# Will this change to a Trainium2 kernel pass its check?

The kernel runs 3 model parts in a row (bertl, mixerl, mpt1b) on the 8 cores of one Trainium2 chip. It is written with Tile and Bass and kept as a source tree under src/, which a build step joins into one file. The check builds it, runs it in the instruction-level simulator with the race detector on, and compares the outputs with a reference. The source before the change passes.

## The change

~~~diff
--- a/src/bertl/attention.py
+++ b/src/bertl/attention.py
@@ -10,20 +10,21 @@
     k.free[7] = s.dve.mark(nc.vector.tensor_copy(out=a["cols0"][:], in_=out))
     s.act.wait(k.free[7])
     s.dve.wait(k.free[7])
-def idle(k, n):
+def idle(k, n, bank):
     a = k.a
+    rhs = a["ones"][:].unsqueeze(1).broadcast_to([128, 2, 128])
     for _ in range(n):
-        rhs = a["ones"][:].unsqueeze(1).broadcast_to([128, 4, 128])
-        k.nc.tensor.matmul(a.bank(6).rearrange("p (a b) -> p a b", a=4), lhsT=a["ones"][:], rhs=rhs, start=True, stop=True)
+        k.nc.tensor.matmul(a.bank(bank)[:, :256].rearrange("p (a b) -> p a b", a=2), lhsT=a["ones"][:], rhs=rhs, start=True, stop=True)
 def project(k):
     flips = lambda tiles, dve: chain(*(inproj.flip_tile(k, j, dve) for j in tiles))
-    for j in range(5):
+    for j in range(3):
         run(inproj.flip_tile(k, j))
-        idle(k, 2 if j < 3 else 0)
+        idle(k, 2 if j < 2 else 0, 6)
     columns(k)
-    run(inproj.queries_keys(k, 0, 0, dve=True))
-    run(flips((5,), True))
-    run(inproj.queries_keys(k, 0, 320, dve=True))
+    for c0, w, j in ((0, "wq", 3), (0, "wk", 4), (320, "wq", 5), (320, "wk", None)):
+        run(inproj.project(k, w, 0, c0, 320, dve=True))
+        if j is not None:
+            run(inproj.flip_tile(k, j))
     other = scores.both(k, 0, ((0, 4), (4, 1)))
     weave(flips((6, 7, 8, 9), False), other)
     scores.rows(k) if k.rows_due else None
@@ -45,6 +46,9 @@
         steps, own = probs.pipeline(k, (0, 1, 2), late), residual.own(k)
         for i in steps:
             run(own, 1 if i in (7, 12) else 0)
+            if i == 9:
+                s.pe.wait(k.free[5])
+                idle(k, 6, 5)
         s.ends(s.dve.last(), a["mixA"])
         k.max_banks = (6, 7, 0, 1, 2, 3, 4, 5, 0, 1)
         run(scores.maxima(k, 1, 1, 4))
--- a/src/bertl/inproj.py
+++ b/src/bertl/inproj.py
@@ -47,9 +47,6 @@
         k.free[i].append(line.mark(inst))
         k.qk_ready.setdefault((b, h), []).append(k.free[i][-1])
     yield
-def queries_keys(k, b, c0, dve=False):
-    for w in ("wq", "wk"):
-        yield from project(k, w, b, c0, 320, dve)
 def values(k, b):
     nc, a, s = k.nc, k.a, k.s
     for t0, n in ((0, 4), (4, 1)):
--- a/src/bertl/loads.py
+++ b/src/bertl/loads.py
@@ -8,7 +8,7 @@
     k.stream.load(k.a[vecs], loads, queue)
 def head(k):
     a, ins, load = k.a, k.ins, k.stream.load
-    for name in ("x0", "x1", "x2", "x3", "wq", "x4", "wk", "vecs0", "x5", "x6", "x7", "x8", "x9", "wv"):
+    for name in ("x0", "x1", "x2", "vecs0", "wq", "x3", "wk", "x4", "x5", "x6", "x7", "x8", "x9", "wv"):
         if name == "vecs0":
             vectors(k, name, VECS, k.nc.scalar)
             continue
--- a/src/common/stream.py
+++ b/src/common/stream.py
@@ -1,7 +1,7 @@
 HEAD, DRIP = 12, 2
 class Stream:
     def __init__(self, k):
-        self.k, self.n, self.ring, self.waiting = k, 0, None, []
+        self.k, self.n, self.ring, self.waiting, self.unseen = k, 0, None, [], []
         self.rings = {n: [k.tc.alloc_semaphore(f"load{n}_{i}") for i in range(n)] for n in (HEAD, DRIP)}
         self.turns = dict.fromkeys(self.rings, 0)
         self.soft = k.tc.alloc_semaphore("load_soft")
@@ -15,6 +15,7 @@
         return [(at + i) % ring for i in range(n)]
     def load(self, tensor, parts, queue=None):
         k = self.k
+        self.unseen.append(tensor)
         sem = self.soft if queue is k.nc.gpsimd else self.rings[self.ring][self._next(self.ring)[0]]
         self.n += 1
         with k.tc.tile_critical(name=f"load{self.n}", done={(sem, 16 * len(parts)): [tensor[:]]}):
@@ -31,6 +32,7 @@
         return [(tensor[:, i : i + step, :], rows[:, i : i + step, :]) for i in range(0, kt, step)]
     def weight(self, tensor, src, c0=0):
         k, ring, pieces = self.k, self.rings[self.ring], self._pieces(tensor, src, c0)
+        self.unseen.append(tensor)
         counts, done = [0] * len(ring), {}
         self.n += 1
         with k.tc.tile_critical(name=f"load{self.n}", done=done):
@@ -42,6 +44,10 @@
             done.update({(ring[r], c): [tensor[:]] for r, c in enumerate(counts) if c})
     def row(self, tensor, src):
         self.load(tensor, [(tensor[:], src[:].unsqueeze(0).broadcast_to(list(tensor.shape)))])
+    def settle(self):
+        pool = self.k.nc.gpsimd
+        pool.keepalive_nop([pool.lower_ap(t[:]) for t in self.unseen])
+        self.unseen = []
     def later(self, src, *columns):
         for tensor, c0 in columns:
             self.waiting += [(tensor, *piece) for piece in self._pieces(tensor, src, c0)]
--- a/src/schedule.py
+++ b/src/schedule.py
@@ -32,6 +32,7 @@
         consts.matrices(k)
         bertl_loads.value_bias(k)
         bertl_loads.own_rows(k)
+        k.stream.unseen = []
         bertl_loads.rest(k)
         bertl_loads.vectors(k, "vecs1", mixerl.VECS)
         mixerl_loads.weights(k)
@@ -54,7 +55,8 @@
     with Link(k, "attention", 4, [a[n][:] for n in ("recvA", "recvB", "allxA0", "allxA1")]) as link:
         group_a(k)
         link.scatter(a["recvA"][:], a["mixA"][:], "R p S t -> S p R t")
-        warm(k, 10, 0)
+        k.stream.settle()
+        warm(k, 8, 3)
         outproj.project_a(k)
         group_b(k, lambda k: outproj.flip(k, "A"))
         first = link.gather(a["allxA0"][:], a["x1TA"][:, 0], "R p k t -> S p R k t", hold=None)
~~~

## Review

Nothing has been read yet. The change touches src/bertl/attention.py, src/bertl/inproj.py, src/bertl/loads.py, src/common/stream.py and src/schedule.py. The schedule holds the order of loads and links. Where do unseen and settle fall in it?

~~~text
$ cat -n src/schedule.py | sed -n '1,80p'
1	from itertools import islice
2	from src.bertl import config as bertl
3	from src.bertl import loads as bertl_loads
4	from src.bertl import outproj, residual, secondnorm
5	from src.bertl import plan as bertl_plan
6	from src.bertl.attention import group_a, group_b
7	from src.common import consts, mlp, plan, rows, stream
8	from src.common.arena import Arena, plan_of
9	from src.common.ctx import BF, Ctx
10	from src.common.exchange import Link
11	from src.common.output import copy_out, rows_out, send_piece, store_pieces
12	from src.common.section import Sems
13	from src.common.warm import warm
14	from src.mixerl import channelnorm, finish, tokenmix, tokennorm
15	from src.mixerl import config as mixerl
16	from src.mixerl import loads as mixerl_loads
17	from src.mixerl import plan as mixerl_plan
18	from src.mpt1b import config as mpt1b
19	from src.mpt1b import finish as mpt1b_finish
20	from src.mpt1b import fold, norm
21	from src.mpt1b import loads as mpt1b_loads
22	from src.mpt1b import plan as mpt1b_plan
23	def run(tc, ins, outs):
24	    k = Ctx(tc, ins, outs)
25	    k.a = Arena(tc.nc, plan_of([plan.PLAN, bertl_plan.PLAN, mixerl_plan.PLAN, mpt1b_plan.PLAN]))
26	    k.sems, k.stream = Sems(tc), stream.Stream(k)
27	    k.every = [tc.nc.dram_tensor(f"every{i}", list(o.shape), BF) for i, o in enumerate(outs)]
28	    with tc.manual_schedule():
29	        tc.nc.scalar.preload_act_table_set("natural_log_exp_and_others")
30	        bertl_loads.head(k)
31	        rows.table(k)
32	        consts.matrices(k)
33	        bertl_loads.value_bias(k)
34	        bertl_loads.own_rows(k)
35	        bertl_loads.rest(k)
36	        bertl_loads.vectors(k, "vecs1", mixerl.VECS)
37	        mixerl_loads.weights(k)
38	        k.pid = tc.nc.sync.partition_id()
39	        first_link(k)
40	        second_link(k)
41	        third_link(k)
42	        fourth_link(k)
43	def up(k, w, x, hid, m, layer):
44	    k.stream.drip()
45	    cols, col = ("cols0", bertl.COL["b_up"]) if layer == "bertl" else ("cols1", mixerl.COL["b_c0up"])
46	    mlp.up(k, k.a[w], k.a[x], k.a[hid], m, k.a[cols], col)
47	def down(k, w, hid, j, part):
48	    k.stream.drip()
49	    mlp.down(k, k.a[w], k.a[hid], j, k.a[part])
50	def send_part(k, link, dst, src):
51	    link.scatter(k.a[dst][:], k.a[src][:], "R (S q) n -> S (R q) n", S=8)
52	def first_link(k):
53	    a = k.a
54	    with Link(k, "attention", 4, [a[n][:] for n in ("recvA", "recvB", "allxA0", "allxA1")]) as link:
55	        group_a(k)
56	        link.scatter(a["recvA"][:], a["mixA"][:], "R p S t -> S p R t")
57	        warm(k, 10, 0)
58	        outproj.project_a(k)
59	        group_b(k, lambda k: outproj.flip(k, "A"))
60	        first = link.gather(a["allxA0"][:], a["x1TA"][:, 0], "R p k t -> S p R k t", hold=None)
61	        link.scatter(a["recvB"][:], a["mixB"][:], "R p S t -> S p R t")
62	        k.nc.scalar.preload_act_table_set("gelu_apprx_tanh_and_others")
63	        consts.columns(k, "vecs1", "cols1", 6)
64	        residual.keep(k, "A")
65	        warm(k, 20, 0)
66	        link.landed(first)
67	        link.gather(a["allxA1"][:], a["x1TA"][:, 1], "R p k t -> S p R k t", hold=True)
68	        for m in range(3):
69	            up(k, "wu", "allxA0", "hidA0", m, "bertl")
70	        outproj.project_b(k)
71	        up(k, "wu", "allxA0", "hidA0", 3, "bertl")
72	def second_link(k):
73	    a = k.a
74	    outs = [a[n][:] for n in ("allxB", *(f"rp{j}" for j in range(6)), "ht", "ot")]
75	    with Link(k, "tokens", 10, [*outs, k.every[0][0:768, :]]) as link:
76	        mpt1b_loads.up(k)
77	        for j in range(6):
78	            for m in range(2 * j, 2 * j + 2) if j < 2 else ():
79	                up(k, "wu", "allxA1", "hidA1", m, "bertl")
80	            if j == 1:
~~~

The schedule of src/schedule.py is being read alongside. The attention file holds idle and project; the change adds a use of bank 5 by idle, which already wrote bank 6. Which waits and frees stand around the changed matmuls?

~~~text
$ cat -n src/bertl/attention.py | sed -n '1,70p'
1	from itertools import chain
2	from src.bertl import inproj, probs, residual, scores
3	from src.common.order import run, weave
4	from src.common.section import Section
5	FLIP_AT = 3
6	def columns(k):
7	    nc, a, s = k.nc, k.a, k.s
8	    out = a.bank(7)[:, :22]
9	    s.dve.wait(s.pe.mark(nc.tensor.matmul(out, lhsT=a["vecs0"][:], rhs=a["ident"][:22, :22], start=True, stop=True)))
10	    k.free[7] = s.dve.mark(nc.vector.tensor_copy(out=a["cols0"][:], in_=out))
11	    s.act.wait(k.free[7])
12	    s.dve.wait(k.free[7])
13	def idle(k, n):
14	    a = k.a
15	    for _ in range(n):
16	        rhs = a["ones"][:].unsqueeze(1).broadcast_to([128, 4, 128])
17	        k.nc.tensor.matmul(a.bank(6).rearrange("p (a b) -> p a b", a=4), lhsT=a["ones"][:], rhs=rhs, start=True, stop=True)
18	def project(k):
19	    flips = lambda tiles, dve: chain(*(inproj.flip_tile(k, j, dve) for j in tiles))
20	    for j in range(5):
21	        run(inproj.flip_tile(k, j))
22	        idle(k, 2 if j < 3 else 0)
23	    columns(k)
24	    run(inproj.queries_keys(k, 0, 0, dve=True))
25	    run(flips((5,), True))
26	    run(inproj.queries_keys(k, 0, 320, dve=True))
27	    other = scores.both(k, 0, ((0, 4), (4, 1)))
28	    weave(flips((6, 7, 8, 9), False), other)
29	    scores.rows(k) if k.rows_due else None
30	    weave(chain(inproj.project(k, "wq", 1, 0, 128), inproj.project(k, "wk", 1, 0, 320)), other)
31	    run(other)
32	    run(inproj.project(k, "wk", 1, 320, 320, dve=True))
33	    while k.rows_due:
34	        scores.rows(k)
35	    k.max_banks = (6, 7, 2, 3)
36	    other = scores.both(k, 1, ((0, 1),))
37	    weave(inproj.values(k, 0), other)
38	    scores.rows(k)
39	    run(inproj.values(k, 1))
40	def group_a(k):
41	    a = k.a
42	    with Section(k, "attention") as s:
43	        project(k)
44	        late = inproj.project(k, "wq", 1, 128, 512, dve=True, bank=6, stops=(1, 3, 4, 5, 6))
45	        steps, own = probs.pipeline(k, (0, 1, 2), late), residual.own(k)
46	        for i in steps:
47	            run(own, 1 if i in (7, 12) else 0)
48	        s.ends(s.dve.last(), a["mixA"])
49	        k.max_banks = (6, 7, 0, 1, 2, 3, 4, 5, 0, 1)
50	        run(scores.maxima(k, 1, 1, 4))
51	        run(own)
52	        names = [f"x{j}" for j in range(10)] + [f"p{i}" for i in range(4)]
53	        names += ["xT0", "xT1", "ident", "ones", "wq", "wk", "wv", "vecs0", "cols0", "q0", "q1", "k0", "k1", "v", "bv", "nm", "part", "neg", "ls", "rec"]
54	        leave(k, names)
55	def leave(k, names):
56	    a, s = k.a, k.s
57	    for line in (s.pe, s.act, s.dve):
58	        if line.last():
59	            s.ends(line.last(), *(a[n] for n in names))
60	    for bank in range(8):
61	        for mark in k.free[bank] if isinstance(k.free[bank], list) else [k.free[bank]]:
62	            if mark:
63	                s.ends(mark, a.pairs[bank // 2])
64	def group_b(k, flip):
65	    with Section(k, "group_b") as s:
66	        for i in probs.pipeline(k, (3,)):
67	            if i == FLIP_AT:
68	                flip(k)
69	        s.ends(s.dve.last(), k.a["mixB"])
70	        leave(k, ["ident", "q0", "q1", "k0", "k1", "v", "ls", "rec", *(f"p{i}" for i in range(4))])
~~~

The change also touches src/common/stream.py. Which semaphores does it rotate over?

~~~text
$ cat -n src/common/stream.py | sed -n '1,58p'
1	HEAD, DRIP = 12, 2
2	class Stream:
3	    def __init__(self, k):
4	        self.k, self.n, self.ring, self.waiting = k, 0, None, []
5	        self.rings = {n: [k.tc.alloc_semaphore(f"load{n}_{i}") for i in range(n)] for n in (HEAD, DRIP)}
6	        self.turns = dict.fromkeys(self.rings, 0)
7	        self.soft = k.tc.alloc_semaphore("load_soft")
8	        self.gate_sem, self.gates = k.tc.alloc_semaphore("gate"), 0
9	        self.use(HEAD)
10	    def use(self, ring):
11	        self.ring = ring
12	    def _next(self, ring, n=1):
13	        at = self.turns[ring]
14	        self.turns[ring] += n
15	        return [(at + i) % ring for i in range(n)]
16	    def load(self, tensor, parts, queue=None):
17	        k = self.k
18	        sem = self.soft if queue is k.nc.gpsimd else self.rings[self.ring][self._next(self.ring)[0]]
19	        self.n += 1
20	        with k.tc.tile_critical(name=f"load{self.n}", done={(sem, 16 * len(parts)): [tensor[:]]}):
21	            for out, src in parts:
22	                (queue or k.nc.sync).dma_start(out=out, in_=src).then_inc(sem, 16)
23	    def indirect(self, tensors, start):
24	        self.n += 1
25	        with self.k.tc.tile_critical(name=f"load{self.n}", done={(self.soft, 16): [t[:] for t in tensors]}):
26	            start().then_inc(self.soft, 16)
27	    def _pieces(self, tensor, src, c0):
28	        kt, m = tensor.shape[1], tensor.shape[2]
29	        rows = src[:, c0 : c0 + m].rearrange("(k p) m -> p k m", p=128)
30	        step = max(1, 1024 // m)
31	        return [(tensor[:, i : i + step, :], rows[:, i : i + step, :]) for i in range(0, kt, step)]
32	    def weight(self, tensor, src, c0=0):
33	        k, ring, pieces = self.k, self.rings[self.ring], self._pieces(tensor, src, c0)
34	        counts, done = [0] * len(ring), {}
35	        self.n += 1
36	        with k.tc.tile_critical(name=f"load{self.n}", done=done):
37	            for r, (out, rows) in zip(self._next(self.ring, len(pieces)), pieces):
38	                if counts[r]:
39	                    k.nc.sync.wait_ge(ring[r], counts[r])
40	                k.nc.sync.dma_start(out=out, in_=rows).then_inc(ring[r], 16)
41	                counts[r] += 16
42	            done.update({(ring[r], c): [tensor[:]] for r, c in enumerate(counts) if c})
43	    def row(self, tensor, src):
44	        self.load(tensor, [(tensor[:], src[:].unsqueeze(0).broadcast_to(list(tensor.shape)))])
45	    def later(self, src, *columns):
46	        for tensor, c0 in columns:
47	            self.waiting += [(tensor, *piece) for piece in self._pieces(tensor, src, c0)]
48	    def drip(self, n=1):
49	        k = self.k
50	        for tensor, out, src in self.waiting[:n]:
51	            sem = self.rings[DRIP][self._next(DRIP)[0]]
52	            self.n += 1
53	            self.gates += 1
54	            with k.tc.tile_critical(name=f"load{self.n}", done={(sem, 16): [tensor[:]]}):
55	                k.nc.tensor.nop().then_inc(self.gate_sem, 1)
56	                k.nc.sync.wait_ge(self.gate_sem, self.gates)
57	                k.nc.sync.dma_start(out=out, in_=src).then_inc(sem, 16)
58	        del self.waiting[:n]
~~~

stream.py shows that load, except on the gpsimd queue, gives a ring semaphore by turn over 12 names, and that weight takes one turn for each piece. Which queue do the loads of head use, and what follows them?

~~~text
$ cat -n src/bertl/loads.py | sed -n '1,34p'
1	from src.bertl.config import GROUPS, VECS
2	from src.common import rows
3	def vectors(k, vecs, parts, queue=None):
4	    loads, at = [], 0
5	    for name, n in parts:
6	        loads.append((k.a[vecs][at : at + n, :], k.ins[name][:].rearrange("(n p) -> n p", p=128)))
7	        at += n
8	    k.stream.load(k.a[vecs], loads, queue)
9	def head(k):
10	    a, ins, load = k.a, k.ins, k.stream.load
11	    for name in ("x0", "x1", "x2", "x3", "wq", "x4", "wk", "vecs0", "x5", "x6", "x7", "x8", "x9", "wv"):
12	        if name == "vecs0":
13	            vectors(k, name, VECS, k.nc.scalar)
14	            continue
15	        if name[0] == "x":
16	            j = int(name[1:])
17	            src = ins["bertl_x"][j * 128 : (j + 1) * 128, :]
18	        else:
19	            src = ins["bertl_w_" + name[1]][:, :].rearrange("(p k) m -> p k m", k=8)
20	        load(a[name], [(a[name][:], src)])
21	def value_bias(k):
22	    k.stream.load(k.a["bv"], [(k.a["bv"][0:1, :], k.ins["bertl_b_v"][:].unsqueeze(0))], k.nc.gpsimd)
23	def own_rows(k):
24	    rows.own(k, k.ins["bertl_x"], *((k.a["xo" + g], tiles[0], len(tiles)) for g, (tiles, _) in GROUPS.items()))
25	def rest(k):
26	    a, ins, stream = k.a, k.ins, k.stream
27	    stream.row(a["r_bo"], ins["bertl_b_o"])
28	    stream.weight(a["wo"], ins["bertl_w_o"])
29	    for n, src in (("ba", "b_a"), ("bd", "b_down"), ("ga", "g_a")):
30	        stream.row(a["r_" + n], ins["bertl_" + src])
31	    stream.weight(a["wu"], ins["bertl_w_up"])
32	    stream.weight(a["wd"], ins["bertl_w_down"])
33	    for n, src in (("gm", "g_m"), ("bm", "b_m")):
34	        stream.row(a["r_" + n], ins["bertl_" + src])
~~~

attention.py shows idle writing bank 6 without a wait and group_a running late projections with bank=6. The changed project order calls inproj.project and flip_tile directly. Which banks and waits do these two use?

~~~text
$ cat -n src/bertl/inproj.py | sed -n '1,72p'
1	from src.bertl.config import COL
2	from src.common.ctx import ACT, ALU
3	def flip_tile(k, j, dve=True):
4	    nc, a, s = k.nc, k.a, k.s
5	    x, out = a[f"x{j}"], a[f"xT{j // 5}"]
6	    c = slice(j % 5 * 128, (j % 5 + 1) * 128)
7	    k.xt_ready[j] = []
8	    for half in range(2):
9	        i = 2 * (j % 2) + half
10	        bank = a.bank(i)
11	        s.pe.wait(k.free[i])
12	        for n in range(4):
13	            f = 4 * half + n
14	            mm = nc.tensor.matmul(bank[:, n * 128 : (n + 1) * 128], lhsT=x[:, f::8], rhs=a["ident"][:], start=True, stop=True)
15	        full = s.pe.mark(mm)
16	        src, dst = bank.rearrange("p (n t) -> p n t", n=4), out[:, 4 * half : 4 * half + 4, c]
17	        if half and dve:
18	            s.dve.wait(full)
19	            k.free[i] = s.dve.mark(nc.vector.tensor_copy(out=dst, in_=src))
20	        else:
21	            s.act.wait(full)
22	            k.free[i] = s.act.mark(nc.scalar.copy(out=dst, in_=src))
23	        k.xt_ready[j].append(k.free[i])
24	        yield
25	def turn(k):
26	    k.turns += 1
27	    return 4 + k.turns % 2
28	def project(k, w, b, c0, n, dve=False, bank=None, stops=(2, 5)):
29	    nc, a, s = k.nc, k.a, k.s
30	    cols, i = slice(b * 640 + c0, b * 640 + c0 + n), turn(k) if bank is None else bank
31	    bank = a.bank(i)[:, :n]
32	    s.pe.wait(k.free[i], *(k.xt_ready[5 * b + j] for j in range(c0 // 128, (c0 + n + 127) // 128)))
33	    for f in range(8):
34	        mm = nc.tensor.matmul(bank, lhsT=a[w][:, f, :], rhs=a[f"xT{b}"][:, f, c0 : c0 + n], start=f == 0, stop=f == 7)
35	        if f in stops:
36	            yield
37	    full, k.free[i] = s.pe.mark(mm), []
38	    for h in range(2):
39	        hp = slice(64 * h, 64 * h + 64)
40	        col = a["cols0"][hp, COL["b_" + w[1]] : COL["b_" + w[1]] + 1]
41	        line = s.dve if h and dve else s.act
42	        line.wait(full)
43	        if h and dve:
44	            inst = nc.vector.tensor_scalar(out=a[w[1] + "1"][hp, cols], in0=bank[hp], scalar1=col, scalar2=None, op0=ALU.add)
45	        else:
46	            inst = nc.scalar.activation(out=a[f"{w[1]}{h}"][hp, cols], in_=bank[hp], func=ACT.Identity, bias=col)
47	        k.free[i].append(line.mark(inst))
48	        k.qk_ready.setdefault((b, h), []).append(k.free[i][-1])
49	    yield
50	def queries_keys(k, b, c0, dve=False):
51	    for w in ("wq", "wk"):
52	        yield from project(k, w, b, c0, 320, dve)
53	def values(k, b):
54	    nc, a, s = k.nc, k.a, k.s
55	    for t0, n in ((0, 4), (4, 1)):
56	        i = turn(k)
57	        bank = a.bank(i)
58	        s.pe.wait(k.free[i], *(m for j in range(5) for m in k.xt_ready[5 * b + j]))
59	        for t in range(n):
60	            for f in range(8):
61	                lhsT = a[f"xT{b}"][:, f, (t0 + t) * 128 : (t0 + t + 1) * 128]
62	                out = bank[:, t * 128 : (t + 1) * 128]
63	                nc.tensor.matmul(out, lhsT=lhsT, rhs=a["wv"][:, f, :], start=f == 0, stop=False)
64	            mm = nc.tensor.matmul(out, lhsT=a["ones"][:], rhs=a["bv"][:], start=False, stop=True)
65	            if t < n - 1:
66	                yield
67	        s.act.wait(s.pe.mark(mm))
68	        src = bank[:, : n * 128].rearrange("p (t h e) -> p t h e", t=n, h=2)
69	        dst = a["v"][:, 5 * b + t0 : 5 * b + t0 + n, :].rearrange("p t (x e) -> p t x e", x=4)[:, :, 0:4:3, :]
70	        k.free[i] = s.act.mark(nc.scalar.copy(out=dst, in_=src))
71	        k.v_ready[b] = k.free[i]
72	        yield
~~~

attention.py iterates over probs.pipeline, and the change adds a wait on free[5] and six matmuls into bank 5 at step 9. Which banks does the pipeline write and read at that step?

~~~text
$ cat -n src/bertl/probs.py | sed -n '1,59p'
1	from src.common.ctx import ACT, ALU
2	from src.common.order import run
3	LAG = 2
4	CHUNKS = ((0, 0, 3, "A", 0, 1, 4), (0, 3, 2, "A", 3, 1, 6), (1, 0, 1, "A", 5, 0, 4), (1, 1, 4, "B", 0, 0, 4))
5	def score(k, c, r):
6	    nc, a, s = k.nc, k.a, k.s
7	    b, t0, n = CHUNKS[c][:3]
8	    w = n * 128
9	    cols = slice((5 * b + t0) * 128, (5 * b + t0 + n) * 128)
10	    keys = slice((5 * b + r) * 128, (5 * b + r + 1) * 128)
11	    i = k.pair_turn = (k.pair_turn + 1) % 2
12	    slot = k.p_turn = (k.p_turn + 1) % 4
13	    s.pe.wait(k.free[2 * i], k.free[2 * i + 1], *(k.row_ready[5 * b + t] for t in range(t0, t0 + n)))
14	    for h in range(2):
15	        mm = nc.tensor.matmul(a.pairs[i][:, h, :w], lhsT=a[f"k{h}"][:, keys], rhs=a[f"q{h}"][:, cols], start=True, stop=True)
16	    s.act.wait(s.pe.mark(mm), k.p_free[slot])
17	    e = s.act.mark(nc.scalar.activation(out=a[f"p{slot}"][:, :, :w], in_=a.pairs[i][:, :, :w], func=ACT.Exp, scale=0.125))
18	    k.free[2 * i] = k.free[2 * i + 1] = e
19	    return e, slot
20	def add(k, c, r, e, slot):
21	    nc, a, s = k.nc, k.a, k.s
22	    b, _, n, _, _, _, bank = CHUNKS[c]
23	    w = n * 128
24	    s.pe.wait(e, k.free[bank], k.free[bank + 1], k.v_ready[b])
25	    for h in range(2):
26	        lhsT = a["v"][:, 5 * b + r, 128 * h : 128 * h + 128]
27	        mm = nc.tensor.matmul(a.bank(bank + h)[:, :w], lhsT=lhsT, rhs=a[f"p{slot}"][:, h, :w], start=r == 0, stop=r == 4)
28	    k.p_free[slot] = k.summed = s.pe.mark(mm)
29	def divide(k, c):
30	    nc, a, s = k.nc, k.a, k.s
31	    _, _, n, group, m0, _, bank = CHUNKS[c]
32	    w = n * 128
33	    b0, b1, ls, rec = a.bank(bank)[:, :w], a.bank(bank + 1)[:, :w], a["ls"][:, :w], a["rec"][:, :w]
34	    s.act.wait(k.summed, k.rec_free)
35	    nc.scalar.activation(out=ls[0:64], in_=b0[64:128], func=ACT.Ln)
36	    s.act.wait(s.act.mark(nc.scalar.activation(out=ls[64:128], in_=b1[0:64], func=ACT.Ln)))
37	    e = s.act.mark(nc.scalar.activation(out=rec, in_=ls, func=ACT.Exp, scale=-1.0))
38	    view = "p (j s q) -> p j s q"
39	    out = a["mix" + group][:].rearrange("p s (j q) -> p j s q", q=16)[:, m0 : m0 + n]
40	    s.dve.wait(e)
41	    for h, src in enumerate((b0, b1)):
42	        hp = slice(64 * h, 64 * h + 64)
43	        i0, i1 = (x[hp].rearrange(view, s=8, q=16) for x in (src, rec))
44	        k.free[bank + h] = k.rec_free = s.dve.mark(nc.vector.tensor_tensor(out=out[hp], in0=i0, in1=i1, op=ALU.mult))
45	def pipeline(k, chunks, other=iter(())):
46	    steps = [(c, r) for c in chunks for r in range(5)]
47	    made, due = [], {}
48	    for i in range(len(steps) + LAG):
49	        if i < len(steps):
50	            made.append(score(k, *steps[i]))
51	        run(other, 1)
52	        if i >= LAG:
53	            c, r = steps[i - LAG]
54	            add(k, c, r, *made[i - LAG])
55	            if r == 4:
56	                due[min(i + CHUNKS[c][5], len(steps) + LAG - 1)] = c
57	        if i in due:
58	            divide(k, due[i])
59	        yield i
~~~

In probs.py chunks 0 and 2 own banks 4 and 5, and line 44 frees bank 5 at divide, due at step 7. Hazards named: bank 5 between two chunks, settle blocking the Pool queue or failing to build. What do the library lines say of keepalive_nop?

~~~text
$ grep -rnE 'keepalive_nop|def lower_ap' lib/concourse
(library or docs, not printed)
~~~

The source lines read so far place tiles through Arena. Which lines of arena.py place the tiles?

~~~text
$ grep -rnE . src/common/arena.py
1:from src.common.ctx import BF, F32, I32
2:BASE = 16512
3:SIZE = 212800
4:BYTES = {BF: 2, F32: 4, I32: 4}
5:def plan_of(layers):
6:    plan = {}
7:    for rows in layers:
8:        for name, row in rows.items():
9:            assert name not in plan, name
10:            plan[name] = row
11:    return plan
12:def check(plan):
13:    spans = []
14:    for name, (off, shape, dt, first, last) in plan.items():
15:        size = BYTES[dt]
16:        for n in shape[1:]:
17:            size *= n
18:        assert off % 32 == 0 and off + size <= SIZE, (name, off, size)
19:        spans.append((off, off + size, first, last, name))
20:    spans.sort()
21:    for i, (lo, hi, first, last, name) in enumerate(spans):
22:        for lo2, hi2, first2, last2, name2 in spans[i + 1 :]:
23:            if lo2 >= hi:
24:                break
25:            assert last < first2 or last2 < first, f"{name} [{lo}, {hi}) and {name2} [{lo2}, {hi2}) share bytes in one phase"
26:class Arena:
27:    def __init__(self, nc, plan):
28:        check(plan)
29:        self.nc, self.plan, self.placed = nc, plan, {}
30:        self.pairs = [nc.alloc_psum_tensor(f"pair{i}", [128, 2, 512], F32) for i in range(4)]
31:    def __getitem__(self, name):
32:        if name not in self.placed:
33:            off, shape, dt, _, _ = self.plan[name]
34:            self.placed[name] = self.nc.alloc_sbuf_tensor_at(name, list(shape), dt, offset=BASE + off)
35:        return self.placed[name]
36:    def bank(self, i):
37:        return self.pairs[i // 2][:, i % 2, :]
~~~

settle makes Pool wait for the loads of rest, vecs1 and the mixerl weights. Their places and lives are set by the plan files. What does src/bertl/plan.py say of each tile?

~~~text
$ grep -rnE . src/bertl/plan.py
1:from src.common.ctx import BF, F32
2:PLAN = {
3:    "part": (4384, (128, 10, 2, 2), F32, 0, 1),
4:    "bv": (4544, (128, 128), BF, 0, 0),
5:    "neg": (4800, (128, 10, 2), F32, 0, 0),
6:    "wo": (34816, (128, 8, 1024), BF, 0, 2),
7:    "hidB": (38912, (128, 4, 4, 128), BF, 3, 3),
8:    "wu": (51200, (128, 8, 512), BF, 0, 3),
9:    "wd": (59392, (128, 4, 1024), BF, 0, 3),
10:    "recvA": (86016, (128, 8, 96), BF, 0, 1),
11:    "recvB": (87552, (128, 8, 64), BF, 0, 2),
12:    "y0B": (86016, (64, 1024), BF, 4, 5),
13:    "allxA0": (88576, (128, 8, 8, 48), BF, 0, 2),
14:    "allxA1": (94720, (128, 8, 8, 48), BF, 0, 2),
15:    "allxB": (100864, (128, 8, 8, 64), BF, 0, 3),
16:    "xT0": (129536, (128, 8, 640), BF, 0, 0),
17:    "xT1": (139776, (128, 8, 640), BF, 0, 0),
18:    "s": (133632, (128, 1024), F32, 1, 3),
19:    "t": (137728, (128, 1024), F32, 1, 3),
20:    "s2": (141824, (128, 1024), F32, 1, 4),
21:    "x1TA": (145920, (128, 2, 8, 48), BF, 1, 1),
22:    "t2": (145920, (128, 1024), F32, 2, 4),
23:    "wq": (150016, (128, 8, 128), BF, 0, 0),
24:    "wk": (152064, (128, 8, 128), BF, 0, 0),
25:    "wv": (154112, (128, 8, 128), BF, 0, 0),
26:    "q0": (156160, (128, 1280), BF, 0, 1),
27:    "q1": (158720, (128, 1280), BF, 0, 1),
28:    "k0": (161280, (128, 1280), BF, 0, 1),
29:    "k1": (163840, (128, 1280), BF, 0, 1),
30:    "v": (168960, (128, 10, 256), BF, 0, 1),
31:    "nm": (174080, (128, 10, 128), BF, 0, 1),
32:    "mixA": (176640, (128, 8, 96), BF, 0, 1),
33:    "mixB": (178176, (128, 8, 64), BF, 0, 1),
34:    "xbA": (183808, (96, 1024), F32, 0, 1),
35:    "xbB": (187904, (64, 1024), F32, 0, 2),
36:    "xoA": (202240, (96, 1024), BF, 0, 1),
37:    "xoB": (204288, (64, 1024), BF, 0, 1),
38:    "nrmB": (192000, (64, 1024), BF, 1, 2),
39:    "nrmA": (196096, (96, 1024), BF, 1, 1),
40:    "r_bab": (198144, (96, 1024), F32, 0, 2),
(59 lines in all)
~~~

The mixerl files hold the mixerl loads made before the first link and the places of their tiles. Which tensors do the lines of src/mixerl named loads or plan load and place?

~~~text
$ grep -rnE 'stream\.|^ +\(?"|Place|PLAN|def |tile|vecs' src/mixerl
src/mixerl/config.py:4:    ("mixerl_b_tu0", 4), ("mixerl_b_td0", 6), ("mixerl_g_c0", 8), ("mixerl_b_c0", 8), ("mixerl_b_c0up", 4), ("mpt1b_g_m", 16),
src/mixerl/tokenmix.py:4:def up(k):
src/mixerl/tokenmix.py:16:def down(k):
src/mixerl/channelnorm.py:6:def norm(k):
src/mixerl/channelnorm.py:20:def flip(k):
src/mixerl/channelnorm.py:29:def keep(k):
src/mixerl/plan.py:2:PLAN = {
src/mixerl/plan.py:3:    "wtu": (6144, (128, 6, 512), BF, 0, 3),
src/mixerl/plan.py:4:    "wtd": (12288, (128, 4, 768), BF, 0, 3),
src/mixerl/plan.py:5:    "cwu": (18432, (128, 8, 512), BF, 0, 4),
src/mixerl/plan.py:6:    "cwd": (26624, (128, 4, 1024), BF, 0, 4),
src/mixerl/plan.py:7:    "r_gt": (79872, (96, 1024), BF, 0, 4),
src/mixerl/plan.py:8:    "r_bt": (81920, (96, 1024), BF, 0, 4),
src/mixerl/plan.py:9:    "r_bcd": (83968, (96, 1024), BF, 0, 4),
src/mixerl/plan.py:10:    "ht": (4544, (128, 6, 128), BF, 1, 3),
src/mixerl/plan.py:11:    "ot": (194048, (96, 1024), BF, 1, 3),
src/mixerl/plan.py:12:    "x1m": (183808, (96, 1024), F32, 3, 4),
src/mixerl/plan.py:13:    "h": (187904, (96, 1024), BF, 3, 3),
src/mixerl/plan.py:14:    "h1": (189952, (128, 4, 128), BF, 3, 3),
src/mixerl/plan.py:15:    "o2": (190976, (128, 6, 128), BF, 3, 3),
src/mixerl/plan.py:16:    "n1": (196096, (96, 1024), BF, 3, 3),
src/mixerl/plan.py:17:    "n1T0": (206848, (128, 8, 64), BF, 3, 4),
src/mixerl/plan.py:18:    "n1T1": (207872, (128, 8, 32), BF, 3, 4),
src/mixerl/plan.py:19:    "alln0": (88576, (128, 8, 8, 64), BF, 3, 4),
src/mixerl/plan.py:20:    "alln1": (96768, (128, 8, 8, 32), BF, 3, 4),
src/mixerl/plan.py:21:    "mhid0": (109056, (128, 4, 4, 128), BF, 4, 4),
src/mixerl/plan.py:22:    "mhid1": (113152, (128, 4, 2, 128), BF, 4, 4),
src/mixerl/plan.py:23:    "y1": (204800, (96, 1024), BF, 4, 5),
src/mixerl/plan.py:26:    PLAN[f"mpart{_j}"] = (115200 + 2048 * _j, (128, 1024), BF, 4, 4)
src/mixerl/plan.py:27:    PLAN[f"mrp{_j}"] = (_at, (128, 1024), BF, 4, 4)
src/mixerl/tokennorm.py:5:def norm(k):
src/mixerl/finish.py:4:def _add_up(k, part):
src/mixerl/finish.py:6:    tiles, rows, pair = PARTS[part]
src/mixerl/finish.py:9:        for j in tiles:
src/mixerl/finish.py:11:            mm = nc.tensor.matmul(bank, lhsT=a["selA"][:, j, rows], rhs=rhs, start=j == tiles[0], stop=j == tiles[-1])
src/mixerl/finish.py:13:    s.ends(marks[1], a["selA"], *(a[f"mrp{j}"] for j in tiles))
src/mixerl/finish.py:15:def finish(k, part, then=None):
src/mixerl/loads.py:1:def weights(k):
src/mixerl/loads.py:3:    stream.row(a["r_gt"], ins["mixerl_g_t0"])
src/mixerl/loads.py:4:    stream.row(a["r_bt"], ins["mixerl_b_t0"])
(42 lines in all)
~~~

The plan lines show wo, wu, wd and the mixerl weights with first phase 0, and arena.check refuses shared bytes in one phase. The library grep pointed to tile.py line 898, where the collective builds a keepalive. What do lines 850 to 925 do around it, and what pairs with settle?

~~~text
$ cat -n lib/concourse/tile.py | sed -n '850,925p'
(library or docs, not printed)
~~~

tile.py lines 895 to 899 show the collective building the same keepalive_nop from lowered access patterns, so the form of settle is one that the library knows. plan.py was cut after r_bab at line 40, so the places of r_bo, r_ba and the x tiles are unknown. Which bytes and phases do the remaining lines give them?

~~~text
$ cat -n src/bertl/plan.py | sed -n '40,59p'
40	    "r_bab": (198144, (96, 1024), F32, 0, 2),
41	    "x1TB": (202240, (128, 8, 64), BF, 2, 2),
42	    "hidA0": (203264, (128, 4, 3, 128), BF, 2, 2),
43	    "hidA1": (206336, (128, 4, 3, 128), BF, 2, 2),
44	    "y0A": (209408, (96, 1024), BF, 2, 4),
45	}
46	for _i, _n in enumerate(("bo", "ga", "ba", "gm", "bm", "bd")):
47	    PLAN["r_" + _n] = (67584 + 2048 * _i, (96, 1024), BF, 0, 4 if _n in ("gm", "bm") else 2)
48	for _i in range(4):
49	    PLAN[f"p{_i}"] = (109056 + 2048 * _i, (128, 2, 512), BF, 1, 1)
50	PLAN["ls"] = (117248, (128, 512), F32, 1, 1)
51	PLAN["rec"] = (119296, (128, 512), F32, 1, 1)
52	for _j in range(10):
53	    PLAN[f"x{_j}"] = (109056 + 2048 * _j, (128, 1024), BF, 0, 0)
54	for _j in range(6):
55	    PLAN[f"part{_j}"] = (109056 + 2048 * _j, (128, 1024), BF, 2, 3)
56	    PLAN[f"rp{_j}"] = (121344 + 2048 * _j, (128, 1024), BF, 1, 3)
57	for _j in range(4):
58	    PLAN[f"part{6 + _j}"] = (43008 + 2048 * _j, (128, 1024), BF, 3, 4)
59	    PLAN[f"rp{6 + _j}"] = (100864 + 2048 * _j, (128, 1024), BF, 4, 4)
~~~

plan.py lines 46 to 59 place r_bo and the others from phase 0, with later owners of the x bytes, on these lines, in phases 1 to 3. Does the changed kernel pass?

## Verdict

1. The change reorders head loads and projections, adds matmuls in bank 5 at step 9, moves the first warm to pair 3 and adds a Pool nop over the late loads.
2. Projections: inproj.py line 32 waits for xt_ready. Columns 0 to 319 need tiles 0 to 2, columns 320 to 639 tiles 2 to 4, all flipped before; cols0 is waited for in attention.py lines 11 and 12.
3. Bank 5: chunk 0 ends at step 6 and divides at 7 (CHUNKS, LAG 2). Vector marks free[5] after the ACT reads (probs.py lines 34 to 44), so the new wait covers both readers. The adds of chunk 2 start at step 12, behind idle on the tensor queue. The wait names an earlier mark, so no cycle.
4. The risk that weighs most is settle, which blocks Pool for all late loads. They are traced before the link, and the plan lines read give the tiles of rest and of the mixerl weights phase 0, so arena.check keeps others off their bytes in that phase; nothing they wait for stands behind Pool. tile.py line 898 builds the same nop. Not closed: operand limits, and the place of vecs1. It likely passes.

Forecast: passes.

## The check

~~~text
tile_stack_bertl_mixerl_mpt1b.py: 41 modules, 1352 lines
Relative error of output 0 in the simulator: 3.098e-03
Relative error of output 1 in the simulator: 4.708e-03
Relative error of output 2 in the simulator: 5.436e-03
1 passed
~~~

## What the pass rests on

The changed kernel passed with relative errors of at most 5.436e-03, and trace step 3 rests on the wait on free[5]. The lines now in src/ carry the change. At which lines do the wait, the idle call and the matmul stand?

~~~text
$ cat -n src/bertl/attention.py | sed -n '13,55p'
13	def idle(k, n, bank):
14	    a = k.a
15	    rhs = a["ones"][:].unsqueeze(1).broadcast_to([128, 2, 128])
16	    for _ in range(n):
17	        k.nc.tensor.matmul(a.bank(bank)[:, :256].rearrange("p (a b) -> p a b", a=2), lhsT=a["ones"][:], rhs=rhs, start=True, stop=True)
18	def project(k):
19	    flips = lambda tiles, dve: chain(*(inproj.flip_tile(k, j, dve) for j in tiles))
20	    for j in range(3):
21	        run(inproj.flip_tile(k, j))
22	        idle(k, 2 if j < 2 else 0, 6)
23	    columns(k)
24	    for c0, w, j in ((0, "wq", 3), (0, "wk", 4), (320, "wq", 5), (320, "wk", None)):
25	        run(inproj.project(k, w, 0, c0, 320, dve=True))
26	        if j is not None:
27	            run(inproj.flip_tile(k, j))
28	    other = scores.both(k, 0, ((0, 4), (4, 1)))
29	    weave(flips((6, 7, 8, 9), False), other)
30	    scores.rows(k) if k.rows_due else None
31	    weave(chain(inproj.project(k, "wq", 1, 0, 128), inproj.project(k, "wk", 1, 0, 320)), other)
32	    run(other)
33	    run(inproj.project(k, "wk", 1, 320, 320, dve=True))
34	    while k.rows_due:
35	        scores.rows(k)
36	    k.max_banks = (6, 7, 2, 3)
37	    other = scores.both(k, 1, ((0, 1),))
38	    weave(inproj.values(k, 0), other)
39	    scores.rows(k)
40	    run(inproj.values(k, 1))
41	def group_a(k):
42	    a = k.a
43	    with Section(k, "attention") as s:
44	        project(k)
45	        late = inproj.project(k, "wq", 1, 128, 512, dve=True, bank=6, stops=(1, 3, 4, 5, 6))
46	        steps, own = probs.pipeline(k, (0, 1, 2), late), residual.own(k)
47	        for i in steps:
48	            run(own, 1 if i in (7, 12) else 0)
49	            if i == 9:
50	                s.pe.wait(k.free[5])
51	                idle(k, 6, 5)
52	        s.ends(s.dve.last(), a["mixA"])
53	        k.max_banks = (6, 7, 0, 1, 2, 3, 4, 5, 0, 1)
54	        run(scores.maxima(k, 1, 1, 4))
55	        run(own)
~~~

The wait stands at line 50 of src/bertl/attention.py, the idle call at line 51 and its matmul at line 17. Lines 13 to 19 and 34 to 44 of probs.py hold the other side. With the wait alone taken away, do the idle matmuls meet the reads of divide in bank 5?

The wait on free[5] at line 50 guards bank 5 between divide of chunk 0 at step 7 and the six idle matmuls after step 9. Through step 9 the tensor engine has waited for no mark later than the exponential of step 7, which stands on ACT ahead of divide's Ln. Neither the Ln of probs.py line 36 nor the vector multiply of line 44 is then ordered before the matmul of line 17 that overwrites columns 0 to 255. The race detector should report it as a data race in bank 5.

~~~diff
--- a/src/bertl/attention.py
+++ b/src/bertl/attention.py
@@ -47,7 +47,6 @@
         for i in steps:
             run(own, 1 if i in (7, 12) else 0)
             if i == 9:
-                s.pe.wait(k.free[5])
                 idle(k, 6, 5)
         s.ends(s.dve.last(), a["mixA"])
         k.max_banks = (6, 7, 0, 1, 2, 3, 4, 5, 0, 1)
~~~

The build succeeds and the simulator's race detector stops with a RaceCondition on pair2, bank 5, between the idle matmul at attention.py line 17 and a read in divide, probs.py line 36 or 44.

~~~text
tile_stack_bertl_mixerl_mpt1b.py: 41 modules, 1351 lines
E   concourse.bass_interp.WorkerRaceCondition: Worker process crashed during simulation: 1 (exit code 1), 2 (exit code 1), 3 (exit code 1), 4 (exit code 1), 5 (exit code 1), 6 (exit code 1), 7 (exit code 1), 8 (exit code 1)
E   Worker 1 raised bass_rust.PsumBankConflict: PSUM bank conflict (core 0): Activation READ(pair2) and the earlier PE WRITE(pair2) both use PSUM bank 5, partitions 0-31, and nothing orders them: the earlier instruction is PE instruction #306 and engine Activation is only synchronized with PE instructions through #297. Two engines may not access one 2048-byte PSUM bank within the same 32-partition quadrant at the same time, reads included and whether or not their bytes overlap (here partitions 0-127 on PE and 0-63 on Activation): the bank is one single-ported RAM per partition and the hardware does not arbitrate. On trn2 the NEFF runs to completion and NRT reports TRAINIUM_NC_ERROR_TYPE_PSUM_COLLISION (NRT_EXEC_COMPLETED_WITH_ERR, code 1004), a colliding read can return corrupted data and a colliding Activation or DVE write is mostly dropped; measured for every pairing of a PE write, an Activation read or write and a DVE read or write in one block, clean across quadrants and across banks. Order the two with a semaphore wait, or put them on different banks. (neuron-cc's scheduler fenc
E   Prior Instruction I-960 :  PE Matmult out=[dt.float32@pair2_set+512:[[1024, 128], [1, 256]]] in=[dt.bfloat16@timed_kernel/ones_216_set:[[128, 128], [0, 2], [1, 128]], dt.bfloat16@timed_kernel/ones_216_set:[[128, 128], [1, 128]]] start_tensor_calc=True stop_tensor_calc=True tile_size=(128, 128) tile_position=(0, 0)  layer=timed_kernel
E   Current Instruction I-937 : ACT Activation out=[dt.float32@timed_kernel/ls_933_set+32768:[[512, 64], [1, 384]]] in=[dt.float32@pair2_set+512:[[1024, 64], [1, 384]], 0, 1, 0] func=ActivationFunctionType.Ln  update:S[act_1]++1 layer=timed_kernel
E   Prior WRITE AP: PhysicalAccessPattern(ap=[[1024, 128], [1, 256]], offset=512, dtype=dt.float32, dynamic_ap_info=None, memref='pair2', memsetref='pair2_set', shape_register=None, bass_ap=None)
E   Current READ AP: PhysicalAccessPattern(ap=[[1024, 64], [1, 384]], offset=512, dtype=dt.float32, dynamic_ap_info=None, memref='pair2', memsetref='pair2_set', shape_register=None, bass_ap=None)
E   Prior Instruction Traceback:
E     File "test_sim_stack_bertl_mixerl_mpt1b.py", line 1161, in test_tile_stack_bertl_mixerl_mpt1b
E       _rtest()
E     File "test_sim_stack_bertl_mixerl_mpt1b.py", line 867, in test_tile_stack_bertl_mixerl_mpt1b
E       _ret = tile_stack_bertl_mixerl_mpt1b_kernel(tc, ins, outs)
E     File "src/main.py:6, in tile_stack_bertl_mixerl_mpt1b_kernel
E       schedule__run(tc, ins, outs)
E     File "src/schedule.py:40, in schedule__run
E       schedule__first_link(k)
E     File "src/schedule.py:56, in schedule__first_link
E       bertl_attention__group_a(k)
E     File "src/bertl/attention.py:50, in bertl_attention__group_a
E       bertl_attention__idle(k, 6, 5)
E     File "src/bertl/attention.py:17, in bertl_attention__idle
E       k.nc.tensor.matmul(a.bank(bank)[:, :256].rearrange("p (a b) -> p a b", a=2), lhsT=a["ones"][:], rhs=rhs, start=True, stop=True)
E   Current Instruction Traceback:
E     File "test_sim_stack_bertl_mixerl_mpt1b.py", line 1161, in test_tile_stack_bertl_mixerl_mpt1b
E       _rtest()
E     File "test_sim_stack_bertl_mixerl_mpt1b.py", line 867, in test_tile_stack_bertl_mixerl_mpt1b
E       _ret = tile_stack_bertl_mixerl_mpt1b_kernel(tc, ins, outs)
E     File "src/main.py:6, in tile_stack_bertl_mixerl_mpt1b_kernel
E       schedule__run(tc, ins, outs)
E     File "src/schedule.py:40, in schedule__run
E       schedule__first_link(k)
E     File "src/schedule.py:56, in schedule__first_link
E       bertl_attention__group_a(k)
E     File "src/bertl/attention.py:47, in bertl_attention__group_a
E       for i in steps:
E     File "src/bertl/probs.py:58, in bertl_probs__pipeline
E       bertl_probs__divide(k, due[i])
E     File "src/bertl/probs.py:36, in bertl_probs__divide
E       s.act.wait(s.act.mark(nc.scalar.activation(out=ls[64:128], in_=b1[0:64], func=common_ctx__ACT.Ln)))
E   (The other workers' errors are in this exception's `raised`, and on stderr.)
1 failed
~~~

## Why

In src/bertl/attention.py, line 50 makes the tensor engine wait for free[5] before idle, called at line 51, writes bank 5 (pair2). divide in src/bertl/probs.py sets that mark at line 44, on a vector instruction that waits for an activation placed after the Ln read of line 36. The changed kernel passed; with that wait alone removed, worker 1 raised a PsumBankConflict on bank 5 between idle's matmul, line 17, and the Ln read, line 36. The runs do not isolate the new load order, the warm on pair 3 or settle.

In these runs, matmuls reusing bank 5 after divide of chunk 0 held behind a wait on free[5], as add has at probs.py line 24, and idle without it failed.

Read before the verdict: src/schedule.py:1-80, src/bertl/attention.py:1-70, src/common/stream.py:1-58, src/bertl/loads.py:1-34, src/bertl/inproj.py:1-72, src/bertl/probs.py:1-59, lib/concourse/tile.py:850-925, src/bertl/plan.py:40-59.
